# Will this change to a Trainium2 kernel pass its check?

The kernel runs 3 model parts in a row (dcn, ernie, nllbd) on the 8 cores of one Trainium2 chip. It is written with Tile and Bass and kept as a source tree under src/, which a build step joins into one file. The check builds it, runs it in the instruction-level simulator with the race detector on, and compares the outputs with a reference. The source before the change passes.

## The change

~~~diff
--- /dev/null
+++ b/src/common/pipeline.py
@@ -0,0 +1,12 @@
+def run(kit, name: str, engine, fills, empty, tensors: list) -> None:
+    filled, emptied = (kit.tc.alloc_semaphore(f"{name}_{what}") for what in ("filled", "emptied"))
+    done: dict = {}
+    with kit.tc.tile_critical(name=name, done=done):
+        count = 0
+        for last in fills:
+            count += 1
+            last.then_inc(filled, 1)
+            engine.wait_ge(filled, count)
+            empty(count - 1).then_inc(emptied, 1)
+        done[(emptied, count)] = tensors
+
--- a/src/dcn/cross.py
+++ b/src/dcn/cross.py
@@ -1,25 +1,28 @@
+from src.common import pipeline
 from src.common.dims import ALU, P
-from src.dcn.pairs import crossed, product
+from src.dcn.pairs import banks, crossed, fills
 from src.dcn.plan import KO
 def run(kit, layer: int, ring) -> None:
     nc, weight = kit.nc, kit.sb(f"dcn.c{layer}.0")
     first, out = kit.sb("dcn.firstT"), kit.sb(f"dcn.x{layer + 1}T")
     prev = first if layer == 0 else kit.sb("dcn.x1T")
+    sources = [kit.sb("dcn.xT")] if layer == 0 else [prev, kit.sb("dcn.x1T.other")]
+    rhs = [source[:, :, k, :] for source in sources for k in range(2 * KO // len(sources))]
+    terms = [(lambda n, k=k: weight[:, k, n * P : (n + 1) * P], rhs[k]) for k in range(2 * KO)]
+    tiles = banks(ring, KO)
+    parts = [kit.sb("dcn.part", i) for i in range(len(tiles))]
+    def empty(i: int):
+        for j in range(2):
+            n, ps, part = 2 * i + j, tiles[i][:, j], parts[i][:, j]
+            nc.vector.scalar_tensor_tensor(out=part, in0=ps, scalar=kit.vec.col(f"dcn_b_c{layer}", n), in1=first[:, :, n, :], op0=ALU.add, op1=ALU.mult)
+            last = nc.vector.tensor_tensor(out=out[:, :, n, :], in0=part, in1=prev[:, :, n, :], op=ALU.add)
+        return last
+    touched = [weight, *sources, first, out, kit.sb("dcn.cols"), *tiles, *parts]
+    pipeline.run(kit, f"dcn_c{layer}", nc.vector, fills(kit, tiles, terms), empty, unique(touched))
     if layer == 0:
-        rhs = [kit.sb("dcn.xT")[:, :, k, :] for k in range(2 * KO)]
-    else:
-        rhs = [source[:, :, k, :] for source in (prev, kit.sb("dcn.x1T.other")) for k in range(KO)]
-    terms = [(lambda n, k=k: weight[:, k, n * P : (n + 1) * P], rhs[k]) for k in range(2 * KO)]
-    for i, ps in enumerate(product(kit, ring, KO, terms)):
-        part = kit.sb("dcn.part", i)
-        for j in range(2):
-            n = 2 * i + j
-            nc.vector.scalar_tensor_tensor(
-                out=part[:, j], in0=ps[:, j], scalar=kit.vec.col(f"dcn_b_c{layer}", n), in1=first[:, :, n, :], op0=ALU.add, op1=ALU.mult
-            )
-            nc.vector.tensor_tensor(out=out[:, :, n, :], in0=part[:, j], in1=prev[:, :, n, :], op=ALU.add)
-    if layer == 0:
-        kit.net.swap_pairs("dcn.x1T.other", crossed("dcn.x1T.other", out))
+        kit.net.swap_pairs("dcn.x1T.other", crossed(out))
     else:
         kit.net.swap_pairs("dcn.x2T.other", [(lambda landing: landing, out[:, 1])])
+def unique(tiles: list) -> list:
+    return list({tile.tensor.name: tile for tile in tiles}.values())
 
--- a/src/dcn/deep.py
+++ b/src/dcn/deep.py
@@ -1,27 +1,34 @@
+from src.common import pipeline
 from src.common.dims import ACT, F32, HALF, KD, P
 from src.common.mm import accumulate
 from src.dcn.config import WHO
-from src.dcn.pairs import crossed, product
+from src.dcn.pairs import banks, crossed, fills
 from src.dcn.plan import KH, KO
-def _relu(kit, tiles, first: int, out, bias: str) -> None:
-    for i, ps in enumerate(tiles):
+def _relu(kit, name: str, tiles: list, filling, out, bias: str, sources: list) -> None:
+    def empty(i: int):
         for j in range(2):
-            n = first + 2 * i + j
-            kit.nc.scalar.activation(out=out[:, :, n, :], in_=ps[:, j], func=ACT.Relu, bias=kit.vec.col(bias, n), scale=1.0)
+            n = 2 * i + j
+            last = kit.nc.scalar.activation(out=out[:, :, n, :], in_=tiles[i][:, j], func=ACT.Relu, bias=kit.vec.col(bias, n), scale=1.0)
+        return last
+    pipeline.run(kit, name, kit.nc.scalar, filling, empty, [*sources, out, kit.sb("dcn.cols"), *tiles])
 def first(kit, ring) -> None:
     xT, out = kit.sb("dcn.xT"), kit.sb("dcn.h1T")
-    for half in range(2):
-        w = kit.sb(f"dcn.d1.{half}")
-        for n0 in range(0, 4, 2):
-            terms = [(lambda n, k=k, n0=n0: w[:, k, (n0 + n) * P : (n0 + n + 1) * P], xT[:, :, k, :]) for k in range(KD)]
-            _relu(kit, product(kit, ring, 2, terms), 4 * half + n0, out, "dcn_b_d1")
-    kit.net.swap_pairs("dcn.h1T.other", crossed("dcn.h1T.other", out))
+    weights = [kit.sb(f"dcn.d1.{half}") for half in range(2)]
+    tiles = banks(ring, KH)
+    def filling():
+        for i, tile in enumerate(tiles):
+            w, n0 = weights[i // 2], 2 * (i % 2)
+            terms = [(lambda n, k=k: w[:, k, (n0 + n) * P : (n0 + n + 1) * P], xT[:, :, k, :]) for k in range(KD)]
+            yield from fills(kit, [tile], terms)
+    _relu(kit, "dcn_d1", tiles, filling(), out, "dcn_b_d1", [xT, *weights])
+    kit.net.swap_pairs("dcn.h1T.other", crossed(out))
 def second(kit, ring) -> None:
-    terms = []
-    for i, source in enumerate(("dcn.h1T", "dcn.h1T.other")):
-        w, hidden = kit.sb(f"dcn.d2.{i}"), kit.sb(source)
-        terms += [(lambda n, k=k, w=w: w[:, k, n * P : (n + 1) * P], hidden[:, :, k, :]) for k in range(KH)]
-    _relu(kit, product(kit, ring, KO, terms), 0, kit.sb("dcn.h2T"), "dcn_b_d2")
+    terms, hidden = [], [kit.sb("dcn.h1T"), kit.sb("dcn.h1T.other")]
+    weights = [kit.sb(f"dcn.d2.{i}") for i in range(2)]
+    for w, source in zip(weights, hidden):
+        terms += [(lambda n, k=k, w=w: w[:, k, n * P : (n + 1) * P], source[:, :, k, :]) for k in range(KH)]
+    tiles = banks(ring, KO)
+    _relu(kit, "dcn_d2", tiles, fills(kit, tiles, terms), kit.sb("dcn.h2T"), "dcn_b_d2", [*hidden, *weights])
 def last(kit, ring) -> list:
     nc, h2T, out = kit.nc, kit.sb("dcn.h2T"), kit.sb("dcn.sum.out")
     own = []
--- a/src/dcn/pairs.py
+++ b/src/dcn/pairs.py
@@ -1,11 +1,14 @@
 from src.common.dims import F32, P
 from src.dcn.config import TOKENS, WHO
-def product(kit, ring, n_tiles: int, terms: list) -> list:
-    tiles = [ring.next((P, 2, WHO, TOKENS), F32) for _ in range(n_tiles // 2)]
+def banks(ring, n_tiles: int) -> list:
+    return [ring.next((P, 2, WHO, TOKENS), F32) for _ in range(n_tiles // 2)]
+def fills(kit, tiles: list, terms: list):
     for t, (weight, rhs) in enumerate(terms):
-        for n in range(n_tiles):
-            kit.nc.tensor.matmul(tiles[n // 2][:, n % 2, :, :], lhsT=weight(n), rhs=rhs, start=t == 0 and n % 2 == 0, stop=t == len(terms) - 1 and n % 2 == 1)
-    return tiles
-def crossed(landing: str, src) -> list:
+        for n in range(2 * len(tiles)):
+            ends = t == len(terms) - 1 and n % 2 == 1
+            mm = kit.nc.tensor.matmul(tiles[n // 2][:, n % 2, :, :], lhsT=weight(n), rhs=rhs, start=t == 0 and n % 2 == 0, stop=ends)
+            if ends:
+                yield mm
+def crossed(src) -> list:
     return [(lambda out, to=1 - who: out[:, to], src[:, who]) for who in range(WHO)]
 
~~~

## Review

The diff moves the matmul and drain loops of run in src/dcn/cross.py and of first and second in src/dcn/deep.py into tile_critical blocks with hand-made semaphores. The docs folder likely has a page on the subject. Which pages and lines of docs describe tile_critical, done and the waits at the section's borders?

~~~text
$ grep -rnE 'tile_critical|critical section|done=' docs
(library or docs, not printed)
~~~

The docs grep pointed to docs/trainium-docs/programming-models/02-tile.md, lines 118 to 160: between the instructions of a body Tile puts no waits, even on one engine. What is left to the kernel?

~~~text
$ cat -n docs/trainium-docs/programming-models/02-tile.md | sed -n '112,175p'
(library or docs, not printed)
~~~

The docs leave order inside a body to the kernel (02-tile.md line 168 on). Which files are in src, and so where are the PSUM ring and the dcn phase order likely to be found?

~~~text
$ wc -l src/*
    1 src/NAME
  206 src/build.py
   89 src/common/arena.py
   31 src/common/consts.py
   19 src/common/dims.py
   81 src/common/exchange.py
   46 src/common/kit.py
   44 src/common/mm.py
   44 src/common/norms.py
   25 src/common/outputs.py
   10 src/common/softmax.py
   50 src/common/stream.py
   53 src/common/vectors.py
   35 src/common/weave.py
    7 src/dcn/config.py
   24 src/dcn/cross.py
   43 src/dcn/deep.py
   24 src/dcn/enter.py
   10 src/dcn/pairs.py
   65 src/dcn/plan.py
   40 src/dcn/tail.py
   60 src/ernie/attention.py
   30 src/ernie/config.py
   24 src/ernie/enter.py
   19 src/ernie/leave.py
   32 src/ernie/mlp.py
   22 src/ernie/oproj.py
   76 src/ernie/plan.py
   31 src/ernie/qkv.py
   29 src/ernie/rope.py
   18 src/main.py
   33 src/nllbd/attend.py
   10 src/nllbd/config.py
    9 src/nllbd/enter.py
    8 src/nllbd/leave.py
   24 src/nllbd/memory.py
   17 src/nllbd/mlp.py
   22 src/nllbd/narrow.py
   61 src/nllbd/plan.py
   15 src/nllbd/residual.py
   39 src/plan.py
  139 src/schedule.py
 1665 total
~~~

Hazards: the part tile written then read on nc.vector without a wait; PSUM banks shared through the ring; the copies of dcn.part; names merged by unique; blocked engines. How does src/common/arena.py place these tiles?

~~~text
$ cat -n src/common/arena.py | sed -n '1,80p'
1	from dataclasses import dataclass
2	from src.common.dims import BANK, BANKS, P, size_of
3	ALIGN = 32
4	MARGIN = 12.0
5	FAR = 15.0
6	@dataclass(frozen=True)
7	class Stage:
8	    name: str
9	    start: float
10	    end: float
11	    fills: bool = False
12	@dataclass(frozen=True)
13	class Slot:
14	    name: str
15	    shape: tuple
16	    dtype: object
17	    born: str
18	    dies: str
19	    copies: int = 1
20	    @property
21	    def stride(self) -> int:
22	        n = size_of(self.dtype)
23	        for d in self.shape[1:]:
24	            n *= d
25	        return -(-n // ALIGN) * ALIGN
26	    @property
27	    def nbytes(self) -> int:
28	        return self.stride * self.copies
29	def place(slots: list[Slot], stages: list[Stage]) -> tuple[dict[str, int], int]:
30	    at = {s.name: (i, s) for i, s in enumerate(stages)}
31	    life = {}
32	    for s in slots:
33	        (a, born), (b, dies) = at[s.born], at[s.dies]
34	        assert s.name not in life and born.start <= dies.end, s.name
35	        life[s.name] = (a, born, b, dies)
36	    def before(x, y) -> bool:
37	        (_, _, end, dies), (start, born, _, _) = x, y
38	        if dies.fills == born.fills:
39	            return end < start and dies.end + MARGIN <= born.start
40	        return dies.end + FAR <= born.start
41	    def apart(x, y) -> bool:
42	        return before(x, y) or before(y, x)
43	    done: list[tuple[int, int, tuple]] = []
44	    offsets = {}
45	    for slot in sorted(slots, key=lambda s: (-s.nbytes, life[s.name][0], life[s.name][2])):
46	        mine = life[slot.name]
47	        busy = sorted((lo, hi) for lo, hi, other in done if not apart(mine, other))
48	        start = 0
49	        for lo, hi in busy:
50	            if start + slot.nbytes <= lo:
51	                break
52	            start = max(start, hi)
53	        offsets[slot.name] = start
54	        done.append((start, start + slot.nbytes, mine))
55	    return offsets, max(hi for _, hi, _ in done)
56	class Ring:
57	    def __init__(self, arena: "Arena", first: int, count: int):
58	        assert first + count <= BANKS
59	        self.arena, self.first, self.count, self.turn = arena, first, count, 0
60	    def next(self, shape, dtype, name: str = "ps"):
61	        nbytes = size_of(dtype)
62	        for d in shape[1:]:
63	            nbytes *= d
64	        wide = -(-nbytes // BANK)
65	        if self.turn % self.count + wide > self.count:
66	            self.turn = 0
67	        bank = self.first + self.turn % self.count
68	        self.turn = (self.turn + wide) % self.count
69	        return self.arena.bank(bank, shape, dtype, name)
70	class Arena:
71	    def __init__(self, sbuf, psum, slots: list[Slot], stages: list[Stage], limit: int):
72	        self.sbuf, self.psum = sbuf, psum
73	        self.slots = {s.name: s for s in slots}
74	        self.offsets, self.total = place(slots, stages)
75	        assert self.total <= limit, f"the plan takes {self.total} bytes of a partition, {limit} are there"
76	        self.tiles: dict[tuple[str, int], object] = {}
77	    def sb(self, name: str, copy: int = 0):
78	        slot = self.slots[name]
79	        copy %= slot.copies
80	        if (name, copy) not in self.tiles:
~~~

Those placement questions also need the declared slots. Does src/dcn/plan.py give dcn.part its shape, count and lifetime, and what are KO and KH?

~~~text
$ cat -n src/dcn/plan.py | sed -n '1,65p'
1	from concourse import bass
2	from src.common.arena import Slot
3	from src.common.dims import BF16, D, F32, HALF, KD, P
4	from src.common.stream import Load, whole
5	from src.common.vectors import Group
6	from src.dcn.config import HIDDEN, OWN, TOKENS, WHO
7	KO, KH = OWN // P, HIDDEN // P
8	GROUPS = [
9	    Group("dcn.cols", {"dcn_b_c0": OWN, "dcn_b_d1": HIDDEN, "dcn_b_c1": OWN, "dcn_b_d2": OWN}, "dcn.in", "dcn.in", "dcn.d2"),
10	    Group("dcn.rows", dict.fromkeys(("dcn_b_c2", "dcn_b_n", "dcn_b_d3"), D), "dcn.in", "", "dcn.c2"),
11	]
12	WEIGHTS = {"c0": (KD, OWN, "c0"), "d1": (KD, HIDDEN, "d1"), "c1": (KD, OWN, "c1"), "d2": (2 * KH, OWN, "d2"), "c2": (KD, D, "c2"), "d3": (KO, D, "d3")}
13	def pieces(name: str) -> list[tuple[str, int, int]]:
14	    k_tiles, columns, _ = WEIGHTS[name]
15	    if name == "d3":
16	        return [(f"dcn.d3.{i}", 0, i * HALF) for i in range(2)]
17	    return [(f"dcn.{name}.{i}", k, c) for i, (k, c) in enumerate((k, c) for k in range(0, k_tiles, KD) for c in range(0, columns, HALF))]
18	def slots() -> list[Slot]:
19	    out = []
20	    for name, (k_tiles, _, stage) in WEIGHTS.items():
21	        out += [Slot(slot, (P, min(k_tiles, KD), HALF), BF16, "dcn.in", f"dcn.{stage}") for slot, _, _ in pieces(name)]
22	    return out + [
23	        Slot("dcn.x", (P, D), BF16, "dcn.in", "dcn.c2"),
24	        Slot("dcn.x.other", (P, D), BF16, "dcn.in", "dcn.in"),
25	        Slot("dcn.xT", (P, WHO, KD, TOKENS), BF16, "dcn.in", "dcn.d1"),
26	        Slot("dcn.firstT", (P, WHO, KO, TOKENS), BF16, "dcn.in", "dcn.c1"),
27	        Slot("dcn.x1T", (P, WHO, KO, TOKENS), BF16, "dcn.c0", "dcn.c1"),
28	        Slot("dcn.x2T", (P, WHO, KO, TOKENS), BF16, "dcn.c1", "dcn.c2"),
29	        Slot("dcn.part", (P, 2, WHO, TOKENS), F32, "dcn.c0", "dcn.c1", copies=2),
30	        Slot("dcn.h1T", (P, WHO, KH, TOKENS), BF16, "dcn.d1", "dcn.d2"),
31	        Slot("dcn.h2T", (P, WHO, KO, TOKENS), BF16, "dcn.d2", "dcn.d3"),
32	        Slot("dcn.sum.out", (P, D), BF16, "dcn.d3", "dcn.c2"),
33	        Slot("dcn.x3", (P, D), F32, "dcn.c2", "dcn.c2"),
34	        Slot("dcn.gain", (P, D), BF16, "dcn.d1", "dcn.c2"),
35	        Slot("dcn.stat", (P, 2, 6), F32, "dcn.c2", "dcn.c2"),
36	        Slot("dcn.mv", (P, 2), F32, "dcn.c2", "dcn.c2"),
37	        Slot("dcn.rstd", (P, 1), F32, "dcn.c2", "dcn.c2"),
38	        Slot("dcn.y", (P, D), BF16, "dcn.c2", "end"),
39	    ]
40	def landings(born: str) -> list[Slot]:
41	    return [
42	        Slot("dcn.x1T.other", (P, WHO, KO, TOKENS), BF16, born, "dcn.c1"),
43	        Slot("dcn.h1T.other", (P, WHO, KH, TOKENS), BF16, born, "dcn.d2"),
44	        Slot("dcn.x2T.other", (P, KO, TOKENS), BF16, born, "dcn.c2"),
45	        Slot("dcn.sum.in", (P, D), BF16, born, "dcn.c2"),
46	    ]
47	def _piece(name: str, slot: str, first_k: int, column: int) -> Load:
48	    k_tiles = WEIGHTS[name][0]
49	    def rows(half: int):
50	        def source(kit):
51	            cols = kit.ins[f"dcn_w_{name}"][:, column : column + HALF]
52	            if name in ("c0", "d1", "d3"):
53	                return cols.rearrange("(k p) n -> p k n", p=P)
54	            which = kit.parity if half == 0 else 1 - kit.parity
55	            halves = cols.rearrange("(h k p) n -> p h k n", h=2, p=P)
56	            return halves[:, bass.ds(which, 1), :, :].rearrange("p h k n -> p (h k) n")
57	        return source
58	    if name not in ("c1", "c2"):
59	        return whole(slot, rows(first_k // KD))
60	    half = k_tiles // 2
61	    return Load(slot, tuple((lambda tile, h=h: tile[:, h * half : (h + 1) * half, :], rows(h)) for h in range(2)))
62	def loads() -> dict[str, list[Load]]:
63	    gain = whole("dcn.gain", lambda kit: kit.ins["dcn_g_n"].partition_broadcast(P))
64	    out = {"cols": [GROUPS[0].load()], "rows": [GROUPS[1].load(), gain]}
65	    return out | {name: [_piece(name, *piece) for piece in pieces(name)] for name in WEIGHTS}
~~~

The hazard on the part tile turns on what an engine guarantees between its own successive instructions. What do the docs say about DVE pipelining, a read after a write on one engine, and drains between them?

~~~text
$ grep -rnE 'same engine|own engine|pipelin.*(write|read)|in[- ]order|read-after-write|RAW' docs
(library or docs, not printed)
~~~

The docs grep pointed to docs/trainium-docs/engines/02-vector-engine.md line 325: the flush after a DVE operation does not by itself protect a read of its result by the next DVE operation. src/dcn/plan.py line 29 gives dcn.part two copies. By that page, who adds the wait?

~~~text
$ cat -n docs/trainium-docs/engines/02-vector-engine.md | sed -n '315,365p'
(library or docs, not printed)
~~~

02-vector-engine.md line 325 names a semaphore, written by hand in raw code, as one of the things that remove a stale DVE read after a DVE write. src/common/arena.py line 69 hands PSUM to a bank method and lines 77 to 80 cache SBUF tiles by name and copy; the end of the file was not shown whole. How are the tensor names and PSUM tiles made?

~~~text
$ cat -n src/common/arena.py | sed -n '76,89p'
76	        self.tiles: dict[tuple[str, int], object] = {}
77	    def sb(self, name: str, copy: int = 0):
78	        slot = self.slots[name]
79	        copy %= slot.copies
80	        if (name, copy) not in self.tiles:
81	            offset = self.offsets[name] + copy * slot.stride
82	            tile = self.sbuf.tile(list(slot.shape), slot.dtype, offset=offset, name=f"{name.replace('.', '_')}_{copy}")
83	            self.tiles[name, copy] = tile
84	        return self.tiles[name, copy]
85	    def bank(self, bank: int, shape, dtype, name: str):
86	        assert shape[0] <= P
87	        return self.psum.tile(list(shape), dtype, offset=bank * BANK, name=name)
88	    def ring(self, first: int, count: int) -> Ring:
89	        return Ring(self, first, count)
~~~

arena.py line 82 names SBUF tiles by slot and copy. The arena lines leave the bank count of the dcn ring open, so tiles of one section may share a bank. Which lines of src/schedule.py, where they likely lie, make rings and run the dcn stages?

~~~text
$ grep -rnE 'ring|dcn|cross|deep' src/schedule.py
7:from src.dcn import cross, deep, tail
8:from src.dcn import enter as dcn_enter
20:    "nllbd.mix.own": 18.0, "nllbd.mix.cross": 14.0,
29:            dcn(kit)
41:def dcn(kit) -> None:
43:    dcn_enter.load(kit)
44:    kit.enter("dcn.in")
46:    dcn_enter.turned(kit, kit.ring(1, 4))
48:    kit.vec.turn("dcn.cols", kit.ring(1, 1))
49:    kit.enter("dcn.c0")
50:    cross.run(kit, 0, kit.ring(0, 2))
51:    kit.enter("dcn.d1")
52:    deep.first(kit, kit.ring(2, 4))
53:    kit.enter("dcn.c1")
54:    cross.run(kit, 1, kit.ring(0, 2))
55:    kit.enter("dcn.d2")
56:    deep.second(kit, kit.ring(2, 2))
57:    kit.enter("dcn.d3")
58:    sums = deep.last(kit, kit.ring(4, 4))
59:    kit.enter("dcn.c2")
60:    tail.cross(kit, kit.ring(0, 4))
66:    high, landed = kit.ring(6, 2), kit.net.landed
67:    y0 = outputs.Output(kit, "out0", 0, 0, OUTPUTS["out0"], kit.sb("dcn.y")[:])
74:        "nllbd.mix.cross": [lambda: y1.send(2)],
79:    yield from stage("ernie.norm", ernie_enter.run(kit, kit.ring(0, 4)))
80:    kit.vec.turn("ernie.cols", kit.ring(6, 1))
83:    rope.tables(kit, kit.ring(2, 2))
84:    kit.vec.turn("nllbd.turned", kit.ring(7, 1))
86:    yield from stage("nllbd.mem", memory.turned(kit, kit.ring(0, 4)))
88:    yield from stage("ernie.qkv.a", qkv.run(kit, kit.ring(4, 4), A))
89:    yield from stage("ernie.attn.a", attention.attend(kit, A, kit.ring(4, 2), kit.ring(6, 1), kit.ring(7, 1)))
110:    yield from narrow.cross_q(kit, high)
111:    yield from stage("nllbd.cattn", attend.cross(kit, high))
112:    yield from landed("nllbd.mix.cross", 6.0)
123:    low, most, landed = kit.ring(0, 4), kit.ring(0, 5), kit.net.landed
131:    yield from stage("ernie.attn.b", attention.attend(kit, B, kit.ring(0, 4), kit.ring(4, 1), kit.ring(5, 1)))
~~~

schedule.py lines 50 to 56 give rings of 2, 4, 2, 2 banks. Which lines of src/dcn define WHO, TOKENS, HIDDEN and OWN, and use product or dcn.part?

~~~text
$ grep -rnE '^WHO|^TOKENS|^OWN|^HIDDEN|HIDDEN,|= .*WHO|crossed|product|dcn.part|ring\.next' src/dcn
src/dcn/cross.py:2:from src.dcn.pairs import crossed, product
src/dcn/cross.py:13:    for i, ps in enumerate(product(kit, ring, KO, terms)):
src/dcn/cross.py:14:        part = kit.sb("dcn.part", i)
src/dcn/cross.py:22:        kit.net.swap_pairs("dcn.x1T.other", crossed("dcn.x1T.other", out))
src/dcn/config.py:1:TOKENS = 128
src/dcn/config.py:4:HIDDEN = 1024
src/dcn/config.py:5:OWN = 512
src/dcn/config.py:6:WHO = 2
src/dcn/tail.py:12:    back = ring.next((P, 2, KO, P), F32)
src/dcn/tail.py:13:    products = [ring.next((P, HALF), F32) for _ in HALVES]
src/dcn/tail.py:16:    for half, ps in enumerate(products):
src/dcn/plan.py:6:from src.dcn.config import HIDDEN, OWN, TOKENS, WHO
src/dcn/plan.py:9:    Group("dcn.cols", {"dcn_b_c0": OWN, "dcn_b_d1": HIDDEN, "dcn_b_c1": OWN, "dcn_b_d2": OWN}, "dcn.in", "dcn.in", "dcn.d2"),
src/dcn/plan.py:12:WEIGHTS = {"c0": (KD, OWN, "c0"), "d1": (KD, HIDDEN, "d1"), "c1": (KD, OWN, "c1"), "d2": (2 * KH, OWN, "d2"), "c2": (KD, D, "c2"), "d3": (KO, D, "d3")}
src/dcn/plan.py:29:        Slot("dcn.part", (P, 2, WHO, TOKENS), F32, "dcn.c0", "dcn.c1", copies=2),
src/dcn/enter.py:17:            ps = ring.next((P, 4, P), BF16)
src/dcn/pairs.py:3:def product(kit, ring, n_tiles: int, terms: list) -> list:
src/dcn/pairs.py:4:    tiles = [ring.next((P, 2, WHO, TOKENS), F32) for _ in range(n_tiles // 2)]
src/dcn/pairs.py:9:def crossed(landing: str, src) -> list:
src/dcn/deep.py:4:from src.dcn.pairs import crossed, product
src/dcn/deep.py:17:            _relu(kit, product(kit, ring, 2, terms), 4 * half + n0, out, "dcn_b_d1")
src/dcn/deep.py:18:    kit.net.swap_pairs("dcn.h1T.other", crossed("dcn.h1T.other", out))
src/dcn/deep.py:24:    _relu(kit, product(kit, ring, KO, terms), 0, kit.sb("dcn.h2T"), "dcn_b_d2")
src/dcn/deep.py:31:            ps = ring.next((P, HALF), F32)
~~~

The bank size is still open. Which lines of src/common/dims.py give BANK and BANKS?

~~~text
$ grep -rnE = src/common/dims.py
2:P = 128
3:CORES = 8
4:GROUPS = [list(range(CORES))]
5:D = 1024
6:KD = D // P
7:BANK = 2048
8:BANKS = 8
9:HALF = 512
10:BF16 = mybir.dt.bfloat16
11:F32 = mybir.dt.float32
12:ACT = mybir.ActivationFunctionType
13:ALU = mybir.AluOpType
14:AXIS = mybir.AxisListType
15:ALL_AXES = ("core_a", "core_b", "hbm")
~~~

The lines close bank sharing within a section: schedule.py 50 to 56 give rings of 2, 4, 2, 2 banks for KO//2 = 2 and KH//2 = 4 tiles (KO = 512/128, KH = 1024/128), each 2*2*128*4 = 2048 bytes, BANK in dims.py. The detector's own DVE rule remains unread. The PSUM naming question stays open too. What outcome does the check give for the unwaited write and read of dcn.part on nc.vector?

## Verdict

1. The change puts the matmul groups of cross.run, deep.first and deep.second and their drain loops in tile_critical bodies with filled and emptied semaphores. Before, these loops were ordinary Tile code.
2. Main risk: in cross.py's empty, nc.vector.scalar_tensor_tensor writes part and nc.vector.tensor_tensor reads it next, with no wait or increment between. 02-tile.md line 118 says Tile adds no waits between the instructions of a body, even within one engine; 02-vector-engine.md line 325 says that in raw code the semaphore for a DVE read after a DVE write is to be written by hand. Nothing in the body waits for emptied. Nothing orders this pair.
3. PSUM sharing within a section closes: schedule.py lines 50 to 56 give rings of 2, 4, 2 and 2 banks for 2, 4, 2 and 2 tiles of 2*2*128*4 = 2048 bytes, which is BANK; filled orders each matmul before its drain.
4. dcn.part closes: two copies (plan.py line 29) for KO//2 = 2 tiles, with distinct names (arena.py line 82).
5. Counts close in the shown code: each fill adds 1 to filled, each empty 1 to emptied, with semaphores made per section.
6. Open: whether unique merges PSUM tiles named ps, and the detector's exact DVE rule. The activations in deep.py read PSUM and write out, with no dependent pair. The unwaited part read weighs most: likely a data race.

Forecast: data race.

## The check

~~~text
tile_stack_dcn_ernie_nllbd.py: 41 modules, 1525 lines
E   concourse.bass_interp.WorkerRaceCondition: Worker process crashed during simulation: 1 (exit code 1), 2 (exit code 1), 3 (exit code 1), 4 (exit code 1), 5 (exit code 1), 6 (exit code 1), 7 (exit code 1), 8 (exit code 1)
E   Worker 1 raised bass_rust.RaceCondition: Single-core race (core 0)
E   READ(dcn_part_0_310) without proper synchronization with prior op WRITE(dcn_part_0_310) which is DVE instruction #6, but this READ is only synchronized with DVE instructions through #5.
E   Prior Instruction I-345 : DVE TensorScalarPtr wait:S[DVE_88]>=5 out=[dt.float32@dcn_part_0_310_set:[[512, 128], [1, 256]]] in=[dt.float32@ps_308_set:[[512, 128], [1, 256]], dt.float32@dcn_cols_0_305_set:[[20, 128], [1, 1]], dt.bfloat16@dcn_firstT_0_293_set:[[1024, 128], [512, 2], [1, 128]]] op0=AluOpType.add reverse0=False op1=AluOpType.mult reverse1=False apply_transpose=False is_tensor_scalar_addr=False is_scalar_tensor_tensor=True is_tensor_tensor_scan=False negate_second_output=False  layer=timed_kernel
E   Current Instruction I-346 : DVE TensorTensor out=[dt.bfloat16@dcn_x1T_0_307_set:[[1024, 128], [512, 2], [1, 128]]] in=[dt.float32@dcn_part_0_310_set:[[512, 128], [1, 256]], dt.bfloat16@dcn_firstT_0_293_set:[[1024, 128], [512, 2], [1, 128]]] op=AluOpType.add  layer=timed_kernel
E   Prior WRITE AP: PhysicalAccessPattern(ap=[[512, 128], [1, 256]], offset=0, dtype=dt.float32, dynamic_ap_info=None, memref='dcn_part_0_310', memsetref='dcn_part_0_310_set', shape_register=None, bass_ap=None)
E   Current READ AP: PhysicalAccessPattern(ap=[[512, 128], [1, 256]], offset=0, dtype=dt.float32, dynamic_ap_info=None, memref='dcn_part_0_310', memsetref='dcn_part_0_310_set', shape_register=None, bass_ap=None)
E   Shadow view of prior WRITE:131
E   Shadow view of current READ:131
E   Prior Instruction Traceback:
E     File "test_sim_stack_dcn_ernie_nllbd.py", line 1161, in test_tile_stack_dcn_ernie_nllbd
E       _rtest()
E     File "test_sim_stack_dcn_ernie_nllbd.py", line 867, in test_tile_stack_dcn_ernie_nllbd
E       _ret = tile_stack_dcn_ernie_nllbd_kernel(tc, ins, outs)
E     File "src/main.py:18, in tile_stack_dcn_ernie_nllbd_kernel
E       schedule__run(tc, ins, outs)
E     File "src/schedule.py:29, in schedule__run
E       schedule__dcn(kit)
E     File "src/schedule.py:50, in schedule__dcn
E       dcn_cross__run(kit, 0, kit.ring(0, 2))
E     File "src/dcn/cross.py:21, in dcn_cross__run
E       common_pipeline__run(kit, f"dcn_c{layer}", nc.vector, dcn_pairs__fills(kit, tiles, terms), empty, dcn_cross__unique(touched))
E     File "src/common/pipeline.py:10, in common_pipeline__run
E       empty(count - 1).then_inc(emptied, 1)
E     File "src/dcn/cross.py:17, in empty
E       nc.vector.scalar_tensor_tensor(out=part, in0=ps, scalar=kit.vec.col(f"dcn_b_c{layer}", n), in1=first[:, :, n, :], op0=common_dims__ALU.add, op1=common_dims__ALU.mult)
E   Current Instruction Traceback:
E     File "test_sim_stack_dcn_ernie_nllbd.py", line 1161, in test_tile_stack_dcn_ernie_nllbd
E       _rtest()
E     File "test_sim_stack_dcn_ernie_nllbd.py", line 867, in test_tile_stack_dcn_ernie_nllbd
E       _ret = tile_stack_dcn_ernie_nllbd_kernel(tc, ins, outs)
E     File "src/main.py:18, in tile_stack_dcn_ernie_nllbd_kernel
E       schedule__run(tc, ins, outs)
E     File "src/schedule.py:29, in schedule__run
E       schedule__dcn(kit)
E     File "src/schedule.py:50, in schedule__dcn
E       dcn_cross__run(kit, 0, kit.ring(0, 2))
E     File "src/dcn/cross.py:21, in dcn_cross__run
E       common_pipeline__run(kit, f"dcn_c{layer}", nc.vector, dcn_pairs__fills(kit, tiles, terms), empty, dcn_cross__unique(touched))
E     File "src/common/pipeline.py:10, in common_pipeline__run
...
E     File "src/dcn/cross.py:18, in empty
E       last = nc.vector.tensor_tensor(out=out[:, :, n, :], in0=part, in1=prev[:, :, n, :], op=common_dims__ALU.add)
E   caused by RuntimeError: in instruction I-346: OpDebugInfo(OpDebugInfoData { op_name: None, tensorizer_id: None, filename: Some("tile_stack_dcn_ernie_nllbd.py"), lineno: Some(855), bass_funcname: Some("dcn_cross__run.<locals>.empty"), kernel_name: Some("test_tile_stack_dcn_ernie_nllbd:timed_kernel"), 
E   (The other workers' errors are in this exception's `raised`, and on stderr.)
1 failed
~~~

## Finding the cause

The run answered: the detector raises on the read of dcn_part_0_310 by I-346, synchronized with DVE through #5, after the write by I-345, #6. src/ now holds the change. What are the exact lines of src/dcn/cross.py around the two instructions?

~~~text
$ cat -n src/dcn/cross.py | sed -n '1,30p'
1	from src.common import pipeline
2	from src.common.dims import ALU, P
3	from src.dcn.pairs import banks, crossed, fills
4	from src.dcn.plan import KO
5	def run(kit, layer: int, ring) -> None:
6	    nc, weight = kit.nc, kit.sb(f"dcn.c{layer}.0")
7	    first, out = kit.sb("dcn.firstT"), kit.sb(f"dcn.x{layer + 1}T")
8	    prev = first if layer == 0 else kit.sb("dcn.x1T")
9	    sources = [kit.sb("dcn.xT")] if layer == 0 else [prev, kit.sb("dcn.x1T.other")]
10	    rhs = [source[:, :, k, :] for source in sources for k in range(2 * KO // len(sources))]
11	    terms = [(lambda n, k=k: weight[:, k, n * P : (n + 1) * P], rhs[k]) for k in range(2 * KO)]
12	    tiles = banks(ring, KO)
13	    parts = [kit.sb("dcn.part", i) for i in range(len(tiles))]
14	    def empty(i: int):
15	        for j in range(2):
16	            n, ps, part = 2 * i + j, tiles[i][:, j], parts[i][:, j]
17	            nc.vector.scalar_tensor_tensor(out=part, in0=ps, scalar=kit.vec.col(f"dcn_b_c{layer}", n), in1=first[:, :, n, :], op0=ALU.add, op1=ALU.mult)
18	            last = nc.vector.tensor_tensor(out=out[:, :, n, :], in0=part, in1=prev[:, :, n, :], op=ALU.add)
19	        return last
20	    touched = [weight, *sources, first, out, kit.sb("dcn.cols"), *tiles, *parts]
21	    pipeline.run(kit, f"dcn_c{layer}", nc.vector, fills(kit, tiles, terms), empty, unique(touched))
22	    if layer == 0:
23	        kit.net.swap_pairs("dcn.x1T.other", crossed(out))
24	    else:
25	        kit.net.swap_pairs("dcn.x2T.other", [(lambda landing: landing, out[:, 1])])
26	def unique(tiles: list) -> list:
27	    return list({tile.tensor.name: tile for tile in tiles}.values())
~~~

The output printed the error of worker 1 and left the others to check.log. Is any second kind of race, warning on drains, or left-out tensor reported there?

~~~text
$ grep -rnE 'RaceCondition|without proper|SemaphoreRace|[Ww]arning|drain|left out|leaves out' check.log
34:bass_rust.RaceCondition: Single-core race (core 0)
102:bass_rust.RaceCondition: Single-core race (core 6)
170:bass_rust.RaceCondition: Single-core race (core 2)
238:bass_rust.RaceCondition: Single-core race (core 4)
306:bass_rust.RaceCondition: Single-core race (core 1)
374:bass_rust.RaceCondition: Single-core race (core 5)
442:bass_rust.RaceCondition: Single-core race (core 7)
510:bass_rust.RaceCondition: Single-core race (core 3)
574:E   concourse.bass_interp.WorkerRaceCondition: Worker process crashed during simulation: 1 (exit code 1), 2 (exit code 1), 3 (exit code 1), 4 (exit code 1), 5 (exit code 1), 6 (exit code 1), 7 (exit code 1), 8 (exit code 1)
575:E   Worker 1 raised bass_rust.RaceCondition: Single-core race (core 0)
576:E   READ(dcn_part_0_310) without proper synchronization with prior op WRITE(dcn_part_0_310) which is DVE instruction #6, but this READ is only synchronized with DVE instructions through #5.
~~~

A wait of DVE on its own increment is the candidate cure. Which lines in lib/concourse show an engine's own wait_ge inside hand-written code?

~~~text
$ grep -rnE 'vector\.wait_ge\(|scalar\.wait_ge\(' lib/concourse
(library or docs, not printed)
~~~

The lib grep pointed to kernels/custom_comms/ring_reducescatter.py lines 565 and 581, where nc.vector waits for vector_internal_sem. Does nc.vector itself increment that semaphore there?

~~~text
$ cat -n lib/concourse/kernels/custom_comms/ring_reducescatter.py | sed -n '555,600p'
(library or docs, not printed)
~~~

Yes: in ring_reducescatter.py nc.vector increments vector_internal_sem at lines 557 and 571 and waits for it at 565 and 581; the operation after line 581 reads what those increments' writes left. This run tests the same pattern in cross.py. Does the check then pass, or does another race stand behind this one?

The message names a read of dcn_part_0_310 by the DVE tensor_tensor I-346 (cross.py line 18), unordered after the write by the DVE scalar_tensor_tensor I-345 (line 17): the write is DVE instruction #6, while the read is synchronized through #5. Both stand in the tile_critical body that pipeline.run opens, where Tile adds no waits between the body's own instructions, even on one engine. The wait for filled comes before both and emptied is incremented after both, so neither orders the pair. Before the change these were ordinary Tile code and got the wait. The change's call of empty inside the section set it off. The cure keeps the section: both writes of a tile are issued first, each incrementing a new semaphore, and each read waits for its own write's count.

~~~diff
--- a/src/dcn/cross.py
+++ b/src/dcn/cross.py
@@ -11,11 +11,17 @@
     terms = [(lambda n, k=k: weight[:, k, n * P : (n + 1) * P], rhs[k]) for k in range(2 * KO)]
     tiles = banks(ring, KO)
     parts = [kit.sb("dcn.part", i) for i in range(len(tiles))]
+    written = kit.tc.alloc_semaphore(f"dcn_c{layer}_written")
     def empty(i: int):
         for j in range(2):
             n, ps, part = 2 * i + j, tiles[i][:, j], parts[i][:, j]
-            nc.vector.scalar_tensor_tensor(out=part, in0=ps, scalar=kit.vec.col(f"dcn_b_c{layer}", n), in1=first[:, :, n, :], op0=ALU.add, op1=ALU.mult)
-            last = nc.vector.tensor_tensor(out=out[:, :, n, :], in0=part, in1=prev[:, :, n, :], op=ALU.add)
+            nc.vector.scalar_tensor_tensor(
+                out=part, in0=ps, scalar=kit.vec.col(f"dcn_b_c{layer}", n), in1=first[:, :, n, :], op0=ALU.add, op1=ALU.mult
+            ).then_inc(written, 1)
+        for j in range(2):
+            n = 2 * i + j
+            nc.vector.wait_ge(written, n + 1)
+            last = nc.vector.tensor_tensor(out=out[:, :, n, :], in0=parts[i][:, j], in1=prev[:, :, n, :], op=ALU.add)
         return last
     touched = [weight, *sources, first, out, kit.sb("dcn.cols"), *tiles, *parts]
     pipeline.run(kit, f"dcn_c{layer}", nc.vector, fills(kit, tiles, terms), empty, unique(touched))
~~~

The check likely passes. The four writes of dcn.part in a section raise written to 1, 2, 3 and 4 in order, and each read waits for n + 1, so the named pair is ordered. The remaining risk is a second race in the new sections that the first one hid.

~~~text
tile_stack_dcn_ernie_nllbd.py: 41 modules, 1531 lines
Relative error of output 0 in the simulator: 3.303e-03
Relative error of output 1 in the simulator: 4.631e-03
Relative error of output 2 in the simulator: 5.722e-03
1 passed
~~~

The fix was run again with one part left out at a time (lines of the changed kernel):
- src/dcn/cross.py:14: needed; without it: E   NameError: name 'written' is not defined
- src/dcn/cross.py:17: needed; without it: E   concourse.bass_interp.WorkerRaceCondition: Worker process crashed during simulation: 1 (exit code 1), 2 (exit code 1), 3 (exit code 1), 4 (exit code 1), 5 (exit code 1), 6 (exit code 1), 7 (exit c

## Why

In the changed src/dcn/cross.py, nc.vector.scalar_tensor_tensor writes dcn.part and nc.vector.tensor_tensor reads it next, inside the tile_critical section of src/common/pipeline.py. By 02-tile.md, Tile puts no waits between the instructions of such a body, even on one engine. The wait on filled precedes the pair and nothing in the body waits for emptied. The first run raised RaceCondition on dcn_part_0_310: the write is DVE instruction #6, the read was synchronized through #5. The patch with the semaphore written passed; without its edit at line 17 a WorkerRaceCondition came back (tile not printed). That edit also moved both writes ahead of both reads, which the runs do not isolate. Here the read of dcn.part failed with no wait after its write inside the section, and held as ordinary Tile code or behind a wait on the write's increment.

Read before the verdict: docs/trainium-docs/programming-models/02-tile.md:112-175, src/common/arena.py:1-80, src/dcn/plan.py:1-65, docs/trainium-docs/engines/02-vector-engine.md:315-365, src/common/arena.py:76-89.
